# Will this change to a Trainium2 kernel pass its check?

The kernel runs 3 model parts in a row (bertl, olmo1, exaone) on the 8 cores of one Trainium2 chip. It is written with Tile and Bass and kept as a source tree under src/, which a build step joins into one file. The check builds it, runs it in the instruction-level simulator with the race detector on, and compares the outputs with a reference. The source before the change passes.

## The change

~~~diff
--- a/src/bertl/attend.py
+++ b/src/bertl/attend.py
@@ -1,6 +1,7 @@
 from src.bertl.flip import flip, target
 from src.common.base import ACT, ALU, BF, P, X
 from src.common.order import end
+from src.common.warm import fill
 UNITS = [(b, i, h) for b in range(2) for i in range(3) for h in range(2)]
 N = len(UNITS)
 def project(k, w, b, bank):
@@ -32,6 +33,7 @@
                 nc.tensor.wait_ge(out_ve.sem, 1 if u == 0 else 5)
                 nc.tensor.wait_ge(out_ac.sem, 1 if u == 0 else 3)
             e = slice(h * 64, h * 64 + 64)
+            fill(k, sbank[u % 3], 2)
             scored.up(nc.tensor.matmul(sbank[u % 3][:, 0:384], t[f"b_qt{b}"][e, i * P : (i + 1) * P], t[f"b_kt{b}"][e, :], start=True, stop=True))
         def turn(u):
             nc.tensor.wait_ge(scaled.sem, u + 1)
@@ -148,7 +150,7 @@
                 send_mix(0)
         send_mix(1)
         end(ends, made, t["b_wq"], t["b_wk"], t["b_wv"], t["b_xt0"], t["b_xt1"], *(t[f"b_x{i}"] for i in (3, 4, 5)))
-        end(ends, mixed, *(t[f"b_{n}{b}"] for n in ("qt", "kt", "v", "pT") for b in range(2)), t["ident"], t["b_p"])
+        end(ends, mixed, *(t[f"b_{n}{b}"] for n in ("qt", "kt", "v", "pT") for b in range(2)), t["ident"], t["zero"], t["b_p"])
         end(ends, out_ac, t["b_mix"], t["b_bk"], *k.bank)
         end(ends, out_ve, t["b_bq"], t["b_bv"])
         end(ends, by_ve, *k.bank)
--- a/src/bertl/loads.py
+++ b/src/bertl/loads.py
@@ -20,11 +20,11 @@
         at = pid * g.tok + (256 if n == "A" else 0)
         for q in range(g.parts):
             k.nc.sync.dma_start(out=t[f"b_xo{n}"][q * g.tok : (q + 1) * g.tok, :], in_=k.ins["bertl_x"][bass.ds(at, g.tok), q * g.width : (q + 1) * g.width])
+    vectors(k, ROWS[:3])
     k.stream.feed("b_wup", [(t["b_wup"], [(t["b_wup"][:], k.ins["bertl_w_up"][:, :].rearrange("(k p) c -> p k c", p=P))])])
     k.stream.feed("b_wdn", [(t["b_wdn"], [(t["b_wdn"][:], k.ins["bertl_w_down"][:, :].rearrange("(p j) c -> p j c", p=P))])])
-def vectors(k):
-    for r, v in ROWS:
-        for n, g in GROUPS:
-            for dst, src in spread(k.t[f"b_{r}{n}"], k.ins[f"bertl_{v}"], g):
-                k.nc.gpsimd.dma_start(out=dst, in_=src)
+def vectors(k, which):
+    k.stream.feed("b_rows", [(k.t[f"b_{r}{n}"], spread(k.t[f"b_{r}{n}"], k.ins[f"bertl_{v}"], g)) for n, g in GROUPS for r, v in which])
+def third(k):
+    vectors(k, ROWS[3:])
 
--- a/src/common/consts.py
+++ b/src/common/consts.py
@@ -11,6 +11,7 @@
     ("half", 2848, (P, 1), F32),
     ("eps5", 2880, (P, 2), F32),
     ("eps6", 2912, (P, 2), F32),
+    ("zero", 2944, (P, 1), BF),
 ]
 def table(first, last):
     return [(*row, first, last) for row in TABLE]
@@ -22,7 +23,7 @@
             nc.gpsimd.affine_select(t[name][:], t[name][:], pattern=[[-1, P]], compare_op=ALU.not_equal, fill=value, base=-s, channel_multiplier=1)
     def keep(name, pattern, op, value, base=0, mult=1):
         nc.gpsimd.affine_select(t[name][:], t[name][:], pattern=pattern, compare_op=op, fill=value, base=base, channel_multiplier=mult)
-    for name in ("ident", "causal", "swap", "mean2", "mean4", "eye16"):
+    for name in ("zero", "ident", "causal", "swap", "mean2", "mean4", "eye16"):
         fill(name, 0.0)
     fill("ones", 1.0)
     fill("own16", 1.0)
--- a/src/common/stream.py
+++ b/src/common/stream.py
@@ -10,7 +10,7 @@
             done = {}
             with self.k.tc.tile_critical(name=f"{name}{i}", done=done):
                 if gate and not i:
-                    queue.wait_ge(gate.sem, gate.past + gate.n + 1)
+                    queue.wait_ge(gate[0].sem, gate[0].past + gate[0].n + gate[1])
                 for tensor, parts in loads[i : i + RING]:
                     sem = self.sems[self.i % RING]
                     self.i += 1
--- /dev/null
+++ b/src/common/warm.py
@@ -0,0 +1,12 @@
+from src.common.base import P
+from src.common.order import end
+def fill(k, bank, n):
+    zero = k.t["zero"]
+    for _ in range(n):
+        ins = k.nc.tensor.matmul(bank[:], zero[:].to_broadcast([P, P]), zero[:].to_broadcast([P, 512]), start=True, stop=True, skip_group_check=True)
+    return ins
+def bridge(k, bank, n):
+    with k.section("warm") as ends:
+        k.pe[2].up(fill(k, k.bank[bank], n))
+        end(ends, k.pe[2], k.bank[bank], k.t["zero"])
+
--- a/src/olmo1/attend.py
+++ b/src/olmo1/attend.py
@@ -1,5 +1,6 @@
 from src.common.base import ACT, ALU, BF, P, X
 from src.common.order import end
+from src.common.warm import fill
 UNITS = [(h, i) for h in range(2) for i in range(4)]
 N = len(UNITS)
 def run(k):
@@ -19,6 +20,7 @@
             if u >= 3:
                 nc.tensor.wait_ge(exped.sem, u - 2)
             bank, m = sbank[u % 3], width(u)
+            fill(k, bank, 2)
             nc.tensor.matmul(bank[:, 0:m], t[f"o_q{h}"][:, i * P : m], t[f"o_k{h}"][:, 0:m], start=True, stop=False)
             scored.up(nc.tensor.matmul(bank[:, i * P : m], t["ident"][:], t["causal"][:], start=False, stop=True))
         def turn(u):
@@ -90,7 +92,7 @@
             if u == 6:
                 send_mix(0)
         send_mix(1)
-        end(ends, mixed, *(t[f"o_{n}{h}"] for n in "qk" for h in range(2)), t["o_v"], p, pT, t["ident"], t["causal"])
+        end(ends, mixed, *(t[f"o_{n}{h}"] for n in "qk" for h in range(2)), t["o_v"], p, pT, t["ident"], t["causal"], t["zero"])
         for h in range(2):
             end(ends, sent, t[f"o_mix{h}"], mbank[h], at=h + 1)
         end(ends, by_ve, *sbank, *tbank, sm)
--- a/src/olmo1/loads.py
+++ b/src/olmo1/loads.py
@@ -8,8 +8,8 @@
         k.stream.feed("o_cs", [(t[f"o_cs{i}"], [(t[f"o_cs{i}"][:, :, h * 64 : h * 64 + 64], src) for h in range(2)])])
     vecs = [(t["vecs"][16 * i : 16 * i + 16, :], I[n][:].rearrange("(k p) -> k p", p=P)) for i, n in enumerate(("olmo1_g_a", "exaone_g_a2", "exaone_g_m2"))]
     k.stream.feed("vecs", [(t["vecs"], vecs)])
-def projections(k):
-    k.stream.feed("o_raw", [(k.t[f"o_raw{n}"], [(k.t[f"o_raw{n}"][:], k.ins[f"olmo1_w_{n}"][:, :].rearrange("(k p) c -> p k c", p=P))]) for n in "qkv"])
+def projections(k, names):
+    k.stream.feed("o_raw", [(k.t[f"o_raw{n}"], [(k.t[f"o_raw{n}"][:], k.ins[f"olmo1_w_{n}"][:, :].rearrange("(k p) c -> p k c", p=P))]) for n in names])
 def output(k, lo, hi, gate=None):
     wo = k.ins["olmo1_w_o"]
     k.stream.feed(f"o_wo{lo}", [(k.t[f"o_wo{i}"], [(k.t[f"o_wo{i}"][:], wo[i * P : (i + 1) * P, :])]) for i in range(lo, hi)], gate=gate)
--- a/src/schedule.py
+++ b/src/schedule.py
@@ -5,6 +5,7 @@
 from src.common.base import BF
 from src.common.exchange import gather, meeting, scatter
 from src.common.first import Stores, to_first
+from src.common.warm import bridge
 from src.exaone import attend as e_attend, close as e_close, ffn as e_ffn, keys as e_keys, loads as e_loads, out as e_out
 from src.exaone import plan as e_plan, qkv as e_qkv
 from src.olmo1 import attend as o_attend, close as o_close, enter as o_enter, ffn as o_ffn, fold as o_fold, loads as o_loads, out as o_out
@@ -23,13 +24,16 @@
     t = k.t
     b_loads.first(k)
     consts.make(k.nc, t)
-    b_loads.vectors(k)
+    b_loads.second(k)
     o_loads.first(k)
-    b_loads.second(k)
-    o_loads.projections(k)
+    o_loads.projections(k, "qk")
+    b_loads.third(k)
+    o_loads.projections(k, "v")
+    bridge(k, 7, 8)
     b_flip.run(k)
     b_attend.run(k)
     o_tables.run(k)
+    bridge(k, 7, 10)
     with meeting(k, [t["b_got"]]) as m:
         scatter(m, 0, t["b_got"][:], t["b_mix"][:])
     o_fold.run(k, "q")
@@ -40,17 +44,18 @@
             gather(m, i, t[f"b_xg{n}"][:], t[f"b_x1t{n}"][:])
     o_fold.run(k, "k")
     o_fold.run(k, "v")
-    o_loads.output(k, 0, 8, gate=k.pe[0])
-    e_loads.past(k, "k")
+    bridge(k, 7, 16)
+    e_loads.past(k, "k", gate=(k.pe[0], 1))
+    o_loads.output(k, 0, 6)
     b_ffn.up(k, "A")
     with meeting(k, [t[f"b_yg{i}"] for i in range(3)]) as m:
         for i in range(2):
             b_ffn.down(k, "A", 4 * i, 4 * i + 4, t[f"b_yp{i}"])
             scatter(m, i, t[f"b_yg{i}"][:], t[f"b_yp{i}"][:])
         b_ffn.up(k, "B")
+        o_loads.hidden(k, "g", gate=(k.pe[1], 8))
         b_ffn.down(k, "B", 0, 8, t["b_yp2"])
         scatter(m, 2, t["b_yg2"][:], t["b_yp2"][:])
-    o_loads.hidden(k, "g", gate=k.pe[3])
     b_close.run(k, "A", ["b_yg0", "b_yg1"])
     with meeting(k, [t["o_ng"]]) as m:
         o_enter.run(k)
@@ -58,9 +63,10 @@
     b_close.run(k, "B", ["b_yg2"])
     o_enter.residual(k)
     e_keys.run(k)
+    bridge(k, 7, 10)
 def olmo1(k):
     t = k.t
-    o_loads.output(k, 8, 16, gate=k.pe[0])
+    o_loads.output(k, 6, 16, gate=(k.pe[0], 1))
     o_loads.hidden(k, "u")
     o_qkv.run(k)
     y0 = {n: k.nc.dram_tensor(f"y0{n}", [8, 128, g.width], BF) for n, g in GROUPS}
@@ -72,12 +78,14 @@
     with meeting(k, [t["o_got0"], t["o_got1"]]) as m:
         for h in range(2):
             scatter(m, h, t[f"o_got{h}"][:], t[f"o_mix{h}"][:])
+    bridge(k, 7, 12)
     o_out.project(k)
     with meeting(k, [t["o_hgA"], t["o_hgB"]]) as m:
         for i, n in enumerate("AB"):
             o_out.norm(k, n)
             gather(m, i, t[f"o_hg{n}"][:], t[f"o_ht{n}"][:])
-    o_loads.down(k, gate=k.pe[0])
+    bridge(k, 6, 14)
+    o_loads.down(k, gate=(k.pe[0], 1))
     e_loads.attention(k)
     e_loads.past(k, "v")
     o_ffn.gate_up(k, "A", 0, 16)
~~~

## Review

No result has been printed yet. The change adds warm-up matmuls into PSUM banks, a constant named zero, reordered weight loads and a new gate form. The question here is which files src/ holds, so that each definition can be found.

~~~text
$ wc -l src/*
    1 src/NAME
  155 src/bertl/attend.py
   27 src/bertl/close.py
    6 src/bertl/config.py
   42 src/bertl/ffn.py
   25 src/bertl/flip.py
   29 src/bertl/loads.py
   31 src/bertl/out.py
   35 src/bertl/plan.py
  206 src/build.py
   23 src/common/arena.py
   10 src/common/base.py
   40 src/common/consts.py
   15 src/common/exchange.py
   20 src/common/first.py
   31 src/common/order.py
   50 src/common/rows.py
   21 src/common/stream.py
   88 src/exaone/attend.py
   15 src/exaone/close.py
    2 src/exaone/config.py
   21 src/exaone/ffn.py
   25 src/exaone/keys.py
   16 src/exaone/loads.py
   54 src/exaone/out.py
   24 src/exaone/plan.py
   56 src/exaone/qkv.py
   22 src/main.py
   97 src/olmo1/attend.py
   17 src/olmo1/close.py
    4 src/olmo1/config.py
   25 src/olmo1/enter.py
   62 src/olmo1/ffn.py
   15 src/olmo1/fold.py
   23 src/olmo1/loads.py
   33 src/olmo1/out.py
   40 src/olmo1/plan.py
   70 src/olmo1/qkv.py
   21 src/olmo1/tables.py
  156 src/schedule.py
 1653 total
~~~

The listing gave 40 files, among them src/schedule.py at 156 lines and src/common/stream.py. The question here is in which order src/schedule.py runs the sections.

~~~text
$ cat -n src/schedule.py | sed -n '1,80p'
1	from src.bertl import attend as b_attend, close as b_close, ffn as b_ffn, flip as b_flip, loads as b_loads, out as b_out
2	from src.bertl import plan as b_plan
3	from src.bertl.config import GROUPS
4	from src.common import consts
5	from src.common.base import BF
6	from src.common.exchange import gather, meeting, scatter
7	from src.common.first import Stores, to_first
8	from src.exaone import attend as e_attend, close as e_close, ffn as e_ffn, keys as e_keys, loads as e_loads, out as e_out
9	from src.exaone import plan as e_plan, qkv as e_qkv
10	from src.olmo1 import attend as o_attend, close as o_close, enter as o_enter, ffn as o_ffn, fold as o_fold, loads as o_loads, out as o_out
11	from src.olmo1 import plan as o_plan, qkv as o_qkv, tables as o_tables
12	LIFE = ["start", "b_flip", "b_qkv", "b_attend", "b_out", "b_up", "b_down", "b_close", "o_enter", "e_keys", "o_qkv", "o_attend", "o_out"]
13	LIFE += ["o_ffnA", "o_closeA", "e_qkv", "e_attend", "e_flip", "e_mix", "o_upB", "e_out", "e_norm", "e_ffn", "o_downB", "o_closeB", "e_close", "end"]
14	def place(k, arena):
15	    for table in (consts.table("start", "end"), b_plan.table(), o_plan.table(), e_plan.table()):
16	        arena.place(table, LIFE)
17	def run(k):
18	    k.stores = Stores(k)
19	    bertl(k)
20	    olmo1(k)
21	    group_b(k)
22	def bertl(k):
23	    t = k.t
24	    b_loads.first(k)
25	    consts.make(k.nc, t)
26	    b_loads.vectors(k)
27	    o_loads.first(k)
28	    b_loads.second(k)
29	    o_loads.projections(k)
30	    b_flip.run(k)
31	    b_attend.run(k)
32	    o_tables.run(k)
33	    with meeting(k, [t["b_got"]]) as m:
34	        scatter(m, 0, t["b_got"][:], t["b_mix"][:])
35	    o_fold.run(k, "q")
36	    b_out.project(k)
37	    with meeting(k, [t["b_xgA"], t["b_xgB"]]) as m:
38	        for i, (n, g) in enumerate(GROUPS):
39	            b_out.norm(k, n, g)
40	            gather(m, i, t[f"b_xg{n}"][:], t[f"b_x1t{n}"][:])
41	    o_fold.run(k, "k")
42	    o_fold.run(k, "v")
43	    o_loads.output(k, 0, 8, gate=k.pe[0])
44	    e_loads.past(k, "k")
45	    b_ffn.up(k, "A")
46	    with meeting(k, [t[f"b_yg{i}"] for i in range(3)]) as m:
47	        for i in range(2):
48	            b_ffn.down(k, "A", 4 * i, 4 * i + 4, t[f"b_yp{i}"])
49	            scatter(m, i, t[f"b_yg{i}"][:], t[f"b_yp{i}"][:])
50	        b_ffn.up(k, "B")
51	        b_ffn.down(k, "B", 0, 8, t["b_yp2"])
52	        scatter(m, 2, t["b_yg2"][:], t["b_yp2"][:])
53	    o_loads.hidden(k, "g", gate=k.pe[3])
54	    b_close.run(k, "A", ["b_yg0", "b_yg1"])
55	    with meeting(k, [t["o_ng"]]) as m:
56	        o_enter.run(k)
57	        gather(m, 0, t["o_ng"][:], t["o_nt"][:])
58	    b_close.run(k, "B", ["b_yg2"])
59	    o_enter.residual(k)
60	    e_keys.run(k)
61	def olmo1(k):
62	    t = k.t
63	    o_loads.output(k, 8, 16, gate=k.pe[0])
64	    o_loads.hidden(k, "u")
65	    o_qkv.run(k)
66	    y0 = {n: k.nc.dram_tensor(f"y0{n}", [8, 128, g.width], BF) for n, g in GROUPS}
67	    with meeting(k, list(y0.values()), "first0") as m:
68	        for i, n in enumerate("AB"):
69	            to_first(k, m, i, y0[n][:, :, :], lambda r: [(y0[n][r, :, :], t[f"b_y0{n}"][:])])
70	    o_loads.gain(k)
71	    o_attend.run(k)
72	    with meeting(k, [t["o_got0"], t["o_got1"]]) as m:
73	        for h in range(2):
74	            scatter(m, h, t[f"o_got{h}"][:], t[f"o_mix{h}"][:])
75	    o_out.project(k)
76	    with meeting(k, [t["o_hgA"], t["o_hgB"]]) as m:
77	        for i, n in enumerate("AB"):
78	            o_out.norm(k, n)
79	            gather(m, i, t[f"o_hg{n}"][:], t[f"o_ht{n}"][:])
80	    o_loads.down(k, gate=k.pe[0])
~~~

Lines 1 to 80 showed the section order and the LIFE list, but not where k.pe and k.bank are set. The question here is how src/common/order.py defines pe and section, and how end attaches releases.

~~~text
$ cat -n src/common/order.py | sed -n '1,31p'
1	from contextlib import contextmanager
2	class Count:
3	    def __init__(self, tc, name):
4	        self.sem, self.n, self.past = tc.alloc_semaphore(name), 0, 0
5	    def up(self, ins, by=1):
6	        ins.then_inc(self.sem, by)
7	        self.n += by
8	        return self.n
9	class Kit:
10	    def __init__(self, tc, ins, outs):
11	        self.tc, self.nc, self.ins, self.outs = tc, tc.nc, ins, outs
12	        for name, n in (("pe", 4), ("ac", 4), ("ve", 5), ("po", 3)):
13	            setattr(self, name, [Count(tc, f"{name}{i}") for i in range(n)])
14	        self.counts = [*self.pe, *self.ac, *self.ve, *self.po]
15	        self.t = {}
16	    @contextmanager
17	    def section(self, name):
18	        for c in self.counts:
19	            c.past, c.n = c.past + c.n, 0
20	        ends, done = [], {}
21	        with self.tc.tile_critical(name=name, done=done):
22	            yield ends
23	            for c in self.counts:
24	                if c.n:
25	                    done[c.sem, c.n] = []
26	            for c, n, tensors in ends:
27	                done.setdefault((c.sem, n), []).extend(x[:] for x in tensors)
28	def end(ends, count, *tensors, at=None):
29	    ends.append((count, count.n if at is None else at, tensors))
30	def after(engine, count):
31	    engine.wait_ge(count.sem, count.n)
~~~

src/common/order.py lines 17 to 27 showed that a section adds n to past, zeroes n, and declares done counts with the tensors released. The question here is how src/common/stream.py computes the gate value, what RING is, and how its semaphores are shared.

~~~text
$ cat -n src/common/stream.py | sed -n '1,21p'
1	RING = 24
2	class Stream:
3	    def __init__(self, k):
4	        self.k, self.i = k, 0
5	        self.sems = [k.tc.alloc_semaphore(f"load{i}") for i in range(RING)]
6	    def feed(self, name, loads, queue=None, gate=None):
7	        nc = self.k.nc
8	        queue = queue or nc.sync
9	        for i in range(0, len(loads), RING):
10	            done = {}
11	            with self.k.tc.tile_critical(name=f"{name}{i}", done=done):
12	                if gate and not i:
13	                    queue.wait_ge(gate.sem, gate.past + gate.n + 1)
14	                for tensor, parts in loads[i : i + RING]:
15	                    sem = self.sems[self.i % RING]
16	                    self.i += 1
17	                    for dst, src in parts:
18	                        queue.dma_start(out=dst, in_=src).then_inc(sem, 16)
19	                    done[sem, 16 * len(parts)] = [tensor[:]]
20	def spread(dst, vec, g):
21	    return [(dst[q * g.tok : (q + 1) * g.tok, :], vec[q * g.width : (q + 1) * g.width].partition_broadcast(g.tok)) for q in range(g.parts)]
~~~

src/common/stream.py line 13 waits for the gate's past + n + 1, and line 15 rotates 24 load semaphores. src/common/order.py lines 12 to 14 did not show where bank is set. The question here is how src/common/arena.py lays out banks and SBUF offsets, and how it uses the first and last names of a table row.

~~~text
$ cat -n src/common/arena.py | sed -n '1,23p'
1	from src.common.base import BF, F32, P
2	KB = 1024
3	SIZE = 206 * KB
4	class Arena:
5	    def __init__(self, k, stack):
6	        self.k, nc = k, k.nc
7	        stack.enter_context(nc.sbuf_tensor("arena", [P, SIZE // 4], F32))
8	        self.base, self.placed = nc.sbuf_base - SIZE, []
9	        k.bank = [nc.alloc_psum_tensor(f"bank{i}", [P, 512], F32) for i in range(8)]
10	    def place(self, table, life):
11	        for name, at, shape, dtype, first, last in table:
12	            size = (2 if dtype == BF else 4) * _product(shape[1:])
13	            a, b = life.index(first), life.index(last)
14	            assert at % 32 == 0 and at + size <= SIZE and a <= b, name
15	            for other, lo, hi, c, d in self.placed:
16	                assert at >= hi or at + size <= lo or a > d or b < c, f"{name} meets {other}"
17	            self.placed.append((name, at, at + size, a, b))
18	            self.k.t[name] = self.k.nc.alloc_sbuf_tensor_at(name, list(shape), dtype, offset=self.base + at)
19	def _product(shape):
20	    n = 1
21	    for s in shape:
22	        n *= s
23	    return n
~~~

src/common/arena.py line 16 refuses two table rows that overlap both in bytes and in life, while how done works stayed open. The question here is what docs/ states about done= and relative counts.

~~~text
$ grep -rnE 'done=|`done`|done\[|counts? from|both count' docs
(library or docs, not printed)
~~~

The docs grep pointed to docs/trainium-docs/programming-models/02-tile.md lines 118 to 160, where values in done count from the entry of the section. The question here is what rules govern a section and its edges.

~~~text
$ cat -n docs/trainium-docs/programming-models/02-tile.md | sed -n '116,172p'
(library or docs, not printed)
~~~

The docs lines showed that, with done=, values count from the section's entry, that Tile holds an instruction of the body back until prior work on its tensors is done, and that the order of the body's instructions among themselves is the kernel's. Line 154 says that, with done=, two tensors which alloc_sbuf_tensor_at placed on shared bytes under different names are aliases, save one with an SBTensorHandle that the kernel built itself, and that in ordinary code and at the edges of a section accesses to aliases are ordered as if they overlapped in one tensor. The hazards are fill over unread banks, the pe[1] gate, load semaphore reuse, bridge waits and zero. The question here is what precedes fill in src/bertl/attend.py.

~~~text
$ cat -n src/bertl/attend.py | sed -n '1,80p'
1	from src.bertl.flip import flip, target
2	from src.common.base import ACT, ALU, BF, P, X
3	from src.common.order import end
4	UNITS = [(b, i, h) for b in range(2) for i in range(3) for h in range(2)]
5	N = len(UNITS)
6	def project(k, w, b, bank):
7	    for kt in range(8):
8	        ins = k.nc.tensor.matmul(bank[:, 0:384], k.t[f"b_w{w}"][:, kt, :], k.t[f"b_xt{b}"][:, kt, :], start=kt == 0, stop=kt == 7)
9	    return ins
10	def values(k, b, bank):
11	    for i in range(3):
12	        for kt in range(8):
13	            ins = k.nc.tensor.matmul(bank[:, i * P : (i + 1) * P], k.t[f"b_xt{b}"][:, kt, i * P : (i + 1) * P], k.t["b_wv"][:, kt, :], start=kt == 0, stop=kt == 7)
14	    return ins
15	def run(k):
16	    nc, t = k.nc, k.t
17	    scored, flipped, made, mixed = k.pe
18	    maxed, scaled, by_ve, out_ve, recip = k.ve
19	    exped, by_ac, out_ac, _ = k.ac
20	    sbank, tbank, mbank = [k.bank[i] for i in (2, 3, 4)], [k.bank[i] for i in (0, 7)], [k.bank[i] for i in (5, 6)]
21	    qbank, kbank = [k.bank[i] for i in (5, 6)], [k.bank[i] for i in (6, 5)]
22	    xbank = {3: k.bank[0], 4: k.bank[7], 5: k.bank[5]}
23	    sm = t["b_sm"]
24	    def evacuated(u):
25	        return (by_ve.sem, u // 2 + 1) if u % 2 else (by_ac.sem, u // 2 + 1)
26	    with k.section("b_attend") as ends:
27	        def score(u):
28	            b, i, h = UNITS[u]
29	            if u >= 3:
30	                nc.tensor.wait_ge(exped.sem, u - 2)
31	            if u in (0, 6):
32	                nc.tensor.wait_ge(out_ve.sem, 1 if u == 0 else 5)
33	                nc.tensor.wait_ge(out_ac.sem, 1 if u == 0 else 3)
34	            e = slice(h * 64, h * 64 + 64)
35	            scored.up(nc.tensor.matmul(sbank[u % 3][:, 0:384], t[f"b_qt{b}"][e, i * P : (i + 1) * P], t[f"b_kt{b}"][e, :], start=True, stop=True))
36	        def turn(u):
37	            nc.tensor.wait_ge(scaled.sem, u + 1)
38	            if u == 0:
39	                nc.tensor.wait_ge(out_ve.sem, 3)
40	            elif u == 1:
41	                nc.tensor.wait_ge(out_ac.sem, 2)
42	            else:
43	                nc.tensor.wait_ge(*evacuated(u - 2))
44	            bank = tbank[u % 2][:].bitcast(BF)
45	            for j in range(3):
46	                ins = nc.tensor.transpose(bank[:, j * P : (j + 1) * P], t["b_p"][:, u % 4, j * P : (j + 1) * P], t["ident"][:])
47	            flipped.up(ins)
48	        def mix(b):
49	            nc.tensor.wait_ge(out_ve.sem, 2 if b == 0 else 6)
50	            nc.tensor.wait_ge(*evacuated(6 * b + 4))
51	            nc.tensor.wait_ge(*evacuated(6 * b + 5))
52	            for h in range(2):
53	                e = slice(h * 64, h * 64 + 64)
54	                for j in range(3):
55	                    ins = nc.tensor.matmul(mbank[b][e, 0:384], t[f"b_v{b}"][:, j, e], t[f"b_pT{b}"][:, h, j, :], start=j == 0, stop=j == 2)
56	            mixed.up(ins)
57	        made.up(project(k, "q", 0, qbank[0]))
58	        made.up(project(k, "k", 0, kbank[0]))
59	        for u in range(3):
60	            score(u)
61	        made.up(values(k, 0, k.bank[1]))
62	        nc.tensor.wait_ge(out_ve.sem, 1)
63	        for i in (3, 4, 5):
64	            made.up(flip(k, i, xbank[i][:].bitcast(BF)))
65	        for u in range(N):
66	            turn(u)
67	            if u + 3 < N:
68	                score(u + 3)
69	            if u == 1:
70	                nc.tensor.wait_ge(out_ve.sem, 4)
71	                made.up(project(k, "q", 1, qbank[1]))
72	            if u == 2:
73	                made.up(project(k, "k", 1, kbank[1]))
74	            if u == 4:
75	                made.up(values(k, 1, k.bank[1]))
76	            if u == 8:
77	                mix(0)
78	        mix(1)
79	        def best(u):
80	            nc.vector.wait_ge(scored.sem, u + 1)
~~~

src/bertl/attend.py line 30 makes the tensor queue wait, from unit 3 on, for exped u - 2; the added fill would stand behind that wait and ahead of the matmul at line 35. The question here is whether lines 80 to 155 make exped follow every read of that score bank, and which counts release the banks and ident.

~~~text
$ cat -n src/bertl/attend.py | sed -n '79,155p'
79	        def best(u):
80	            nc.vector.wait_ge(scored.sem, u + 1)
81	            if u >= 4:
82	                nc.vector.wait_ge(exped.sem, u - 3)
83	            maxed.up(nc.vector.tensor_reduce(sm[:, u % 4, 0:1], sbank[u % 3][:, 0:384], X, ALU.max, negate=True))
84	        def scale(u):
85	            p, r = t["b_p"][:, u % 4, :], sm[:, u % 4, 2:3]
86	            nc.vector.wait_ge(exped.sem, u + 1)
87	            recip.up(nc.vector.reciprocal(r, sm[:, u % 4, 1:2]))
88	            nc.vector.wait_ge(recip.sem, u + 1)
89	            scaled.up(nc.vector.tensor_scalar(p, p, r, None, ALU.mult))
90	        def copy_ve(u):
91	            b, i, h = UNITS[u]
92	            nc.vector.wait_ge(flipped.sem, u + 1)
93	            by_ve.up(nc.vector.tensor_copy(t[f"b_pT{b}"][:, h, :, i * P : (i + 1) * P], tbank[u % 2][:].bitcast(BF)[:, 0:384].rearrange("p (j c) -> p j c", j=3)))
94	        def queries(b):
95	            nc.vector.wait_ge(made.sem, 7 if b else 1)
96	            out_ve.up(nc.vector.tensor_scalar(t[f"b_qt{b}"][:], qbank[b][:, 0:384], t["b_bq"][:], 0.125, ALU.add, ALU.mult))
97	        def keep_values(b):
98	            nc.vector.wait_ge(made.sem, 9 if b else 3)
99	            out_ve.up(nc.vector.tensor_tensor(t[f"b_v{b}"][:], k.bank[1][:, 0:384].rearrange("p (i c) -> p i c", i=3), t["b_bv"][:].unsqueeze(1).to_broadcast([P, 3, P]), ALU.add))
100	        def keep_x(engine, copy, count, i):
101	            engine.wait_ge(made.sem, i + 1)
102	            count.up(copy(target(k, i), xbank[i][:].bitcast(BF).rearrange("p (k c) -> p k c", k=8)))
103	        queries(0)
104	        for u in range(N + 2):
105	            if u < N:
106	                best(u)
107	            if 0 <= u - 1 < N:
108	                scale(u - 1)
109	            if u >= 2 and u % 2:
110	                copy_ve(u - 2)
111	            if u == 1:
112	                keep_values(0)
113	            if u == 2:
114	                keep_x(nc.vector, nc.vector.tensor_copy, out_ve, 3)
115	                keep_x(nc.vector, nc.vector.tensor_copy, out_ve, 5)
116	            if u == 4:
117	                queries(1)
118	            if u == 7:
119	                keep_values(1)
120	        def expo(u):
121	            nc.scalar.wait_ge(maxed.sem, u + 1)
122	            if u >= 4:
123	                nc.scalar.wait_ge(flipped.sem, u - 3)
124	            exped.up(nc.scalar.activation(t["b_p"][:, u % 4, :], sbank[u % 3][:, 0:384], ACT.Exp, bias=sm[:, u % 4, 0:1], scale=1.0, accum_out=sm[:, u % 4, 1:2]))
125	        def copy_ac(u):
126	            b, i, h = UNITS[u]
127	            nc.scalar.wait_ge(flipped.sem, u + 1)
128	            by_ac.up(nc.scalar.copy(t[f"b_pT{b}"][:, h, :, i * P : (i + 1) * P], tbank[u % 2][:].bitcast(BF)[:, 0:384].rearrange("p (j c) -> p j c", j=3)))
129	        def keys(b):
130	            nc.scalar.wait_ge(made.sem, 8 if b else 2)
131	            out_ac.up(nc.scalar.activation(t[f"b_kt{b}"][:], kbank[b][:, 0:384], ACT.Identity, bias=t["b_bk"][:], scale=1.0))
132	        def send_mix(b):
133	            nc.scalar.wait_ge(mixed.sem, b + 1)
134	            parts = ((0, 8, 64, 96, 0, 256), (0, 2, 0, 64, 256, 384)) if b == 0 else ((2, 8, 0, 64, 0, 384),)
135	            for s0, s1, c0, c1, lo, hi in parts:
136	                out_ac.up(nc.scalar.copy(t["b_mix"][:, s0:s1, c0:c1], mbank[b][:, lo:hi].rearrange("p (s c) -> p s c", s=s1 - s0)))
137	        keys(0)
138	        for u in range(N + 2):
139	            if u < N:
140	                expo(u)
141	            if u >= 2 and u % 2 == 0:
142	                copy_ac(u - 2)
143	            if u == 1:
144	                keep_x(nc.scalar, nc.scalar.copy, out_ac, 4)
145	            if u == 5:
146	                keys(1)
147	            if u == N - 1:
148	                send_mix(0)
149	        send_mix(1)
150	        end(ends, made, t["b_wq"], t["b_wk"], t["b_wv"], t["b_xt0"], t["b_xt1"], *(t[f"b_x{i}"] for i in (3, 4, 5)))
151	        end(ends, mixed, *(t[f"b_{n}{b}"] for n in ("qt", "kt", "v", "pT") for b in range(2)), t["ident"], t["b_p"])
152	        end(ends, out_ac, t["b_mix"], t["b_bk"], *k.bank)
153	        end(ends, out_ve, t["b_bq"], t["b_bv"])
154	        end(ends, by_ve, *k.bank)
155	        end(ends, scaled, t["b_p"], t["b_sm"])
~~~

src/bertl/attend.py line 83 reads a score bank before maxed, line 121 makes the exponential wait for maxed, and line 124 raises exped; with line 30 this orders the fill after both reads from unit 3 on. src/schedule.py lines 43, 53, 63 and 80 hold gates, and the change alters calls of o_loads.output and o_loads.hidden. The question here is which SBUF tables in src/olmo1/plan.py receive o_wo, o_wg and o_raw, with their offsets and lives.

~~~text
$ cat -n src/olmo1/plan.py | sed -n '1,40p'
1	from src.common.arena import KB
2	from src.common.base import BF, F32, P
3	def wo_life(i):
4	    return "b_qkv" if i < 3 else "b_out" if i < 12 else "b_up"
5	def table():
6	    rows = [(f"o_raw{n}", at * KB, (P, 16, 256), BF, "start", "b_up") for n, at in zip("qkv", (19, 27, 85))]
7	    rows += [("o_wf", 163 * KB, (P, 8, 768), BF, "b_out", "o_qkv"), ("o_fold", 175 * KB, (P, 4, 256), F32, "b_out", "b_up")]
8	    rows += [(f"o_cs{i}", (179 + i) * KB, (P, 4, P), BF, "start", "b_flip") for i in range(2)]
9	    rows += [("vecs", 181 * KB, (48, P), BF, "start", "b_flip"), ("cols", 205 * KB + 512, (P, 48), F32, "b_flip", "end")]
10	    rows += [("o_cst", 193 * KB, (P, 2, 512), BF, "b_flip", "o_qkv")]
11	    rows += [("o_n0", 96 * KB, (P, 512), BF, "b_close", "o_enter"), ("o_nt", 97 * KB, (P, 512), BF, "b_close", "o_enter")]
12	    rows += [("o_ng", 175 * KB, (P, 8, 512), BF, "o_enter", "o_qkv")]
13	    rows += [("o_rope", 183 * KB, (P, 4, 512), BF, "o_qkv", "o_qkv")]
14	    rows += [(f"o_{n}{h}", (187 + 2 * h + i) * KB, (P, 512), BF, "o_qkv", "o_attend") for h in range(2) for i, n in enumerate("qk")]
15	    rows += [("o_v", 191 * KB, (P, 4, 256), BF, "o_qkv", "o_attend")]
16	    rows += [("o_p", 183 * KB, (P, 4, 512), BF, "o_attend", "o_attend"), ("o_pT", 195 * KB, (P, 3, 512), BF, "o_attend", "o_attend")]
17	    rows += [(f"o_mix{h}", (198 + h) * KB, (P, 8, 64), BF, "o_attend", "o_out") for h in range(2)]
18	    rows += [(f"o_got{h}", (200 + h) * KB, (P, 8, 64), BF, "o_attend", "o_out") for h in range(2)]
19	    rows += [("o_sm", 205 * KB + 704, (P, 4, 4), F32, "o_attend", "o_attend"), ("o_st0", 205 * KB + 768, (P, 12), F32, "b_close", "o_enter")]
20	    rows += [(f"o_wo{i}", (99 + 4 * i) * KB, (P, 2048), BF, wo_life(i), "o_out") for i in range(16)]
21	    rows += [(f"o_wg{i}", (35 + 4 * i) * KB, (P, 2, 1024), BF, "b_close", "o_upB") for i in range(8)]
22	    rows += [(f"o_wu{i}", (67 + 4 * i) * KB, (P, 2, 1024), BF, "o_qkv", "o_upB") for i in range(8)]
23	    rows += [(f"o_wd{j}", (99 + 4 * j) * KB, (P, 2048), BF, "o_ffnA", "o_downB") for j in range(8)]
24	    rows += [("o_gm", 175 * KB, (P, 512), BF, "o_attend", "o_out"), ("o_hid", 131 * KB, (P, 8, 256), BF, "o_ffnA", "o_downB")]
25	    rows += [("o_u", 195 * KB, (P, 512), F32, "o_out", "o_out")]
26	    rows += [("o_sg", 163 * KB, (P, 2, 256), BF, "o_ffnA", "o_upB")]
27	    for i, n in enumerate("AB"):
28	        rows += [
29	            (f"o_yd{n}", (202 + i) * KB, (P, 512), BF, "o_enter", "o_out"),
30	            (f"o_x1{n}", (167 + 2 * i) * KB, (P, 512), F32, "o_out", "o_close" + n),
31	            (f"o_h2{n}", (171 + i) * KB, (P, 512), BF, "o_out", "o_out"),
32	            (f"o_ht{n}", (173 + i) * KB, (P, 512), BF, "o_out", "o_ffnA"),
33	            (f"o_hg{n}", (176 + 8 * i) * KB, (P, 8, 512), BF, "o_out", "o_ffnA" if n == "A" else "o_upB"),
34	            (f"o_st{n}", 205 * KB + 832 + 64 * i, (P, 12), F32, "o_out", "o_out"),
35	            (f"o_all{n}", (51 + 8 * i) * KB, (P, 8, 512), BF, "e_out", "end"),
36	            (f"o_y1{n}", (164 + i) * KB, (P, 512), BF, "o_close" + n, "end"),
37	        ]
38	    for i in range(2):
39	        rows += [(f"o_yp{i}", (135 + 4 * i) * KB, (P, 8, 256), BF, "o_ffnA", "o_closeB"), (f"o_yg{i}", (143 + 4 * i) * KB, (P, 8, 256), BF, "o_ffnA", "o_closeB")]
40	    return rows
~~~

The change gates the load of o_wg on eight increments of pe[1] while b_ffn.down follows it. The question here is which counts src/bertl/ffn.py raises on pe[1] in up and down, and what down waits for.

~~~text
$ cat -n src/bertl/ffn.py | sed -n '1,42p'
1	from src.bertl.config import A, B
2	from src.common.base import ACT, P
3	from src.common.order import end
4	def up(k, name):
5	    nc, t, g = k.nc, k.t, A if name == "A" else B
6	    made, done = k.pe[0], k.ac[0]
7	    xg, hid, n = t[f"b_xg{name}"], t[f"b_hid{name}"], 8 * g.tok
8	    with k.section(f"b_up{name}") as ends:
9	        for j in range(4):
10	            bank = k.bank[j]
11	            for kt in range(8):
12	                q, b = divmod(kt, g.width // P)
13	                at = b * P + q * g.tok
14	                ins = nc.tensor.matmul(bank[:, 0:n], t["b_wup"][:, kt, j::4], xg[:, :, at : at + g.tok], start=kt == 0, stop=kt == 7)
15	            made.up(ins)
16	            nc.scalar.wait_ge(made.sem, j + 1)
17	            done.up(nc.scalar.activation(hid[:, j, :], bank[:, 0:n], ACT.Gelu_apprx_tanh, bias=t["b_bup"][:, j : j + 1], scale=1.0))
18	        end(ends, made, xg, t["b_wup"])
19	        end(ends, done, hid, t["b_bup"], *k.bank[0:4])
20	def down(k, name, lo, hi, out):
21	    nc, t, g = k.nc, k.t, A if name == "A" else B
22	    made, by_ve, by_ac = k.pe[1], k.ve[0], k.ac[1]
23	    hid, n = t[f"b_hid{name}"], 8 * g.tok
24	    to = out[:].rearrange("p s (b c) -> p s b c", c=g.tok)
25	    with k.section(f"b_down{name}{lo}") as ends:
26	        for i, c in enumerate(range(lo, hi)):
27	            bank = k.bank[4 + i % 4]
28	            if i >= 4:
29	                nc.tensor.wait_ge(*((by_ve if i % 2 else by_ac).sem, (i - 4) // 2 + 1))
30	            for j in range(4):
31	                ins = nc.tensor.matmul(bank[:, 0:n], t["b_wdn"][:, j, c * P : (c + 1) * P], hid[:, j, :], start=j == 0, stop=j == 3)
32	            made.up(ins)
33	            src = bank[:, 0:n].rearrange("p (s c) -> p s c", s=8)
34	            if i % 2:
35	                nc.vector.wait_ge(made.sem, i + 1)
36	                by_ve.up(nc.vector.tensor_copy(to[:, :, i, :], src))
37	            else:
38	                nc.scalar.wait_ge(made.sem, i + 1)
39	                by_ac.up(nc.scalar.copy(to[:, :, i, :], src))
40	        end(ends, made, t["b_wdn"], hid)
41	        end(ends, by_ve, out, *k.bank[4:8])
42	        end(ends, by_ac, out, *k.bank[4:8])
~~~

src/bertl/ffn.py line 32 raises pe[1] once per matmul group, so down B, which reads b_wdn and hid, gives the eight counts of the gate; src/olmo1/plan.py line 21 puts o_wg from 35 KB with life from b_close. The question here is which b tensors share those bytes and until which stage.

~~~text
$ cat -n src/bertl/plan.py | sed -n '1,35p'
1	from src.bertl.config import GROUPS, ROWS
2	from src.common.arena import KB
3	from src.common.base import BF, F32, P
4	def table():
5	    rows = [(f"b_x{i}", (99 + 2 * i) * KB, (P, 1024), BF, "start", "b_flip") for i in range(6)]
6	    rows += [(f"b_xt{b}", (111 + 6 * b) * KB, (P, 8, 384), BF, "b_flip", "b_attend") for b in range(2)]
7	    rows += [(f"b_w{n}", (123 + 2 * i) * KB, (P, 8, P), BF, "start", "b_attend") for i, n in enumerate("qkv")]
8	    for b in range(2):
9	        rows += [(f"b_{n}t{b}", 129 * KB + 768 * (2 * i + b), (P, 384), BF, "b_qkv", "b_attend") for i, n in enumerate("qk")]
10	        rows += [(f"b_v{b}", 132 * KB + 768 * b, (P, 3, P), BF, "b_qkv", "b_attend")]
11	        rows += [(f"b_pT{b}", 136 * KB + 512 + 4608 * b, (P, 2, 3, 384), BF, "b_attend", "b_attend")]
12	    rows += [("b_p", 133 * KB + 512, (P, 4, 384), BF, "b_attend", "b_attend"), ("b_sm", 145 * KB + 512, (P, 4, 4), F32, "b_attend", "b_attend")]
13	    rows += [(f"b_wo{i}", (147 + 4 * i) * KB, (P, 2, 1024), BF, "start", "b_out") for i in range(4)]
14	    for i, (n, _) in enumerate(ROWS):
15	        rows += [(f"b_{n}A", (183 + i) * KB, (P, 512), BF, "start", "b_close"), (f"b_{n}B", 189 * KB + 512 * i, (P, 256), BF, "start", "b_close")]
16	    rows += [(f"b_b{n}", 192 * KB + 32 * i, (P, 4 if n == "up" else 1), F32, "start", "b_down") for i, n in enumerate(("q", "k", "up"))]
17	    rows += [("b_bv", 192 * KB + 256, (P, P), BF, "start", "b_attend")]
18	    rows += [("b_mix", 199 * KB + 512, (P, 8, 96), BF, "b_attend", "b_out"), ("b_got", 201 * KB, (P, 8, 96), BF, "b_attend", "b_out")]
19	    rows += [("b_wup", 35 * KB, (P, 8, 512), BF, "start", "b_down"), ("b_wdn", 43 * KB, (P, 4, 1024), BF, "start", "b_down")]
20	    for n, g in GROUPS:
21	        a = n == "A"
22	        size = g.width * 2
23	        rows += [
24	            (f"b_z{n}", (195 if a else 197) * KB, (P, g.width), F32, "b_out", "b_close"),
25	            (f"b_xo{n}", (198 if a else 199) * KB, (P, g.width), BF, "start", "b_out"),
26	            (f"b_xg{n}", (51 if a else 59) * KB, (P, 8, g.width), BF, "b_out", "b_down"),
27	            (f"b_hid{n}", (63 if a else 67) * KB, (P, 4, 8 * g.tok), BF, "b_up", "b_down"),
28	            (f"b_x1{n}", 93 * KB + (0 if a else 1024), (P, g.width), BF, "b_out", "b_close"),
29	            (f"b_x1t{n}", 94 * KB + (512 if a else 1536), (P, g.width), BF, "b_out", "b_up"),
30	            (f"b_st{n}", 98 * KB + (0 if a else 64), (P, 12), F32, "b_out", "b_close"),
31	            (f"b_y0{n}", 204 * KB + (0 if a else 1024), (P, g.width), BF, "b_close", "o_out"),
32	        ]
33	    rows += [(f"b_yp{i}", (69 + 4 * i) * KB, (P, 8, 256), BF, "b_down", "b_close") for i in range(3)]
34	    rows += [(f"b_yg{i}", (81 + 4 * i) * KB, (P, 8, 256), BF, "b_down", "b_close") for i in range(3)]
35	    return rows
~~~

src/bertl/plan.py line 19 puts b_wdn at 43 KB, 8 KB long (4 times 1024 values of 2 bytes), so o_wg2 at 43 KB and o_wg3 at 47 KB lie on it. The feed now precedes down B. The question here is whether the check meets the cycle between the gated load of o_wg2 and down B.

## Verdict

1. The change moves hidden "g" from behind the down B section to before it and gates the load on pe[1] at past + n + 8. src/bertl/ffn.py line 22 takes pe[1] and line 32 raises it once per matmul group, so the eighth count comes from the last matmul group of down B.
2. src/bertl/plan.py line 19 puts b_wdn at 43 to 51 KB. src/olmo1/plan.py line 21 puts o_wg2 at 43 KB and o_wg3 at 47 KB. Before, the load was traced after the last reader of b_wdn.
3. Now the load is traced first. src/common/arena.py line 18 places both by alloc_sbuf_tensor_at, and 02-tile.md lines 153 and 154 order such aliases at section edges. The matmul at src/bertl/ffn.py line 31 reads b_wdn, so it waits for the loads of o_wg2 and o_wg3. Those stand on the sync queue behind the gate (src/common/stream.py line 13), which waits for that matmul. This cycle weighs most: deadlock. The arena assertion compares LIFE names and does not see it.
4. Fill in the score banks of src/bertl/attend.py is ordered from unit 3 on: lines 30, 83, 121 and 124.
5. Zero at 2944 is free after eps6 (2912 + 8).
6. Open, weighed lower: other users of the bridge banks, and load semaphore reuse after the added row loads.

Forecast: deadlock.

## The check

~~~text
tile_stack_bertl_olmo1_exaone.py: 39 modules, 1511 lines
E   concourse.bass_interp.DeadlockException: Deadlock detected!
Core 6 deadlocked waiting for Sem102 (pe1), sem=20 is_ge 22 in I-8798
Core 6 deadlocked waiting for Sem102 (pe1), sem=20 is_ge 28 in I-8785
Core 6 deadlocked waiting for Sem102 (pe1), sem=20 is_ge 21 in I-8797
Core 6 deadlocked waiting for Sem138 (load21), sem=32 is_ge 48 in I-8796
Core 6 deadlocked waiting for Sem106 (ac1), sem=10 is_ge 14 in I-8806
(cores stuck: [0, 1, 2, 3, 4, 5, 6, 7]; every core's waits and its program are in check.log)
1 failed
~~~

## Finding the cause

The run deadlocked with pe1 at 20 awaiting 28 in I-8785 and load21 at 32 awaiting 48 in I-8796, which fits the forecast cycle. The question here is what check.log gives for I-8785 and I-8796, and whether the tensor named there is b_wdn.

~~~text
$ grep -rnE 'I-(8785|8786|8787|8788|8789|8795|8796|8797)\b' check.log
19: Core 6 deadlocked waiting for Sem102 (pe1), sem=20 is_ge 28 in instruction I-8785
20: Core 6 deadlocked waiting for Sem102 (pe1), sem=20 is_ge 21 in instruction I-8797
21: Core 6 deadlocked waiting for Sem138 (load21), sem=32 is_ge 48 in instruction I-8796
89: I-1408:  SP DMACopy no_sync_deps=[I-8785] wait:S[pe0]>=27 out=[dt.bfloat16@timed_kernel/o_wg0_216_set:[[2048, 128], [1024, 2], [1, 1024]]] in=[dt.bfloat16@olmo1_w_gate_set:[[1024, 128], [131072, 2], [1, 1024]]] queue=qSPDynamicHW mode=Copy oob_is_err=True cce_op=AluOpType.bypass single_packet=False ant_dge_precooke
91: I-8786:  SP EventSemaphore wait:S[load21]>=32  layer=timed_kernel
94: I-8788:  SP EventSemaphore wait:S[DMAHOSTGEN3_88]>=16  layer=timed_kernel
95: I-8789:  SP EventSemaphore wait:S[collective_1_88]>=16 wait:S[load23]>=48  layer=timed_kernel
114: I-1431: ACT TensorCopy no_sync_deps=[I-8797] wait:S[ac1]>=10 out=[dt.bfloat16@timed_kernel/b_yp2_169_set:[[2048, 128], [256, 8], [1, 32]]] in=[dt.float32@bank4_set:[[512, 128], [1, 256]]]  update:S[ac1]++1 layer=timed_kernel
364: Core 0 deadlocked waiting for Sem102 (pe1), sem=20 is_ge 28 in instruction I-8785
365: Core 0 deadlocked waiting for Sem102 (pe1), sem=20 is_ge 21 in instruction I-8797
366: Core 0 deadlocked waiting for Sem138 (load21), sem=32 is_ge 48 in instruction I-8796
434: I-1408:  SP DMACopy no_sync_deps=[I-8785] wait:S[pe0]>=27 out=[dt.bfloat16@timed_kernel/o_wg0_216_set:[[2048, 128], [1024, 2], [1, 1024]]] in=[dt.bfloat16@olmo1_w_gate_set:[[1024, 128], [131072, 2], [1, 1024]]] queue=qSPDynamicHW mode=Copy oob_is_err=True cce_op=AluOpType.bypass single_packet=False ant_dge_precook
436: I-8786:  SP EventSemaphore wait:S[load21]>=32  layer=timed_kernel
439: I-8788:  SP EventSemaphore wait:S[DMAHOSTGEN3_88]>=16  layer=timed_kernel
440: I-8789:  SP EventSemaphore wait:S[collective_1_88]>=16 wait:S[load23]>=48  layer=timed_kernel
500: I-1431: ACT TensorCopy no_sync_deps=[I-8797] wait:S[ac1]>=10 out=[dt.bfloat16@timed_kernel/b_yp2_169_set:[[2048, 128], [256, 8], [1, 32]]] in=[dt.float32@bank4_set:[[512, 128], [1, 256]]]  update:S[ac1]++1 layer=timed_kernel
1260: Core 2 deadlocked waiting for Sem102 (pe1), sem=20 is_ge 28 in instruction I-8785
1261: Core 2 deadlocked waiting for Sem102 (pe1), sem=20 is_ge 21 in instruction I-8797
1262: Core 2 deadlocked waiting for Sem138 (load21), sem=32 is_ge 48 in instruction I-8796
1330: I-1408:  SP DMACopy no_sync_deps=[I-8785] wait:S[pe0]>=27 out=[dt.bfloat16@timed_kernel/o_wg0_216_set:[[2048, 128], [1024, 2], [1, 1024]]] in=[dt.bfloat16@olmo1_w_gate_set:[[1024, 128], [131072, 2], [1, 1024]]] queue=qSPDynamicHW mode=Copy oob_is_err=True cce_op=AluOpType.bypass single_packet=False ant_dge_precoo
1332: I-8786:  SP EventSemaphore wait:S[load21]>=32  layer=timed_kernel
1335: I-8788:  SP EventSemaphore wait:S[DMAHOSTGEN3_88]>=16  layer=timed_kernel
1336: I-8789:  SP EventSemaphore wait:S[collective_1_88]>=16 wait:S[load23]>=48  layer=timed_kernel
[cut]
~~~

check.log shows I-8785 on SP waiting for pe1 at 28 ahead of o_wg0 in I-1408, and I-8796 waiting for load21 at 48; those lines do not name b_wdn. The question here is whether tracing the gated o_wg feed after down B removes the cycle and the check passes.

SP stands at I-8785 until pe1 reaches 28, ahead of the load of o_wg0 (I-1408). I-8796, likely on PE, waits until load21 reaches 48; that is likely the load of o_wg2. pe1 stays at 20, and the missing 8 are raised by down B at src/bertl/ffn.py line 32. The changed src/schedule.py feeds o_loads.hidden "g" before down B with gate (pe[1], 8). b_wdn (43 to 51 KB) shares bytes with o_wg2 and o_wg3, so Tile makes down B's reads wait for those loads, which stand behind a gate that waits for down B. ACT at pe1 21 is held up in turn. Traced after down B, pe[1].n is 8, so the gate for the same total of 28 needs an addition of 0.

~~~diff
--- a/src/schedule.py
+++ b/src/schedule.py
@@ -53,8 +53,8 @@
             b_ffn.down(k, "A", 4 * i, 4 * i + 4, t[f"b_yp{i}"])
             scatter(m, i, t[f"b_yg{i}"][:], t[f"b_yp{i}"][:])
         b_ffn.up(k, "B")
-        o_loads.hidden(k, "g", gate=(k.pe[1], 8))
         b_ffn.down(k, "B", 0, 8, t["b_yp2"])
+        o_loads.hidden(k, "g", gate=(k.pe[1], 0))
         scatter(m, 2, t["b_yg2"][:], t["b_yp2"][:])
     b_close.run(k, "A", ["b_yg0", "b_yg1"])
     with meeting(k, [t["o_ng"]]) as m:
~~~

The check will likely pass: down B no longer waits for o_wg2 and o_wg3, pe1 reaches 28, and the SP queue then starts the o_wg loads at the moment the change intended. The remaining risk is a later fault that the deadlock hid, in the bridges or in the load semaphores.

~~~text
tile_stack_bertl_olmo1_exaone.py: 39 modules, 1511 lines
Relative error of output 0 in the simulator: 3.488e-03
Relative error of output 1 in the simulator: 6.119e-03
Relative error of output 2 in the simulator: 9.056e-03
1 passed
~~~

The fix was run again with one part left out at a time (lines of the changed kernel):
- src/schedule.py:56: needed; without it: E   concourse.bass_interp.DeadlockException: Deadlock detected!
- src/schedule.py:58: needed; without it: E   concourse.bass_interp.WorkerFailure: Worker process crashed during simulation: 1 (exit code 1), 4 (exit code 1), 6 (exit code 1), 8 (exit code 1)

## Why

The change traced the o_wg feed ahead of down B in src/schedule.py, gated on pe[1] at past + n + 8; down B raises those eight counts at src/bertl/ffn.py line 32. In the failing run I-8785, ahead of SP's o_wg0 load, waited for pe1 at 28 with pe1 at 20, while I-8796 waited for load21 at 48. load21 likely stands for the load of o_wg2, whose bytes overlap b_wdn, which down B reads; the printed log lines do not name b_wdn, and no run isolates the overlap. With the feed traced behind down B and an addition of 0, the check passed; with the early feed left in beside it, the run deadlocked again.

Read before the verdict: src/schedule.py:1-80, src/common/order.py:1-31, src/common/stream.py:1-21, src/common/arena.py:1-23, docs/trainium-docs/programming-models/02-tile.md:116-172, src/bertl/attend.py:1-80, src/bertl/attend.py:79-155, src/olmo1/plan.py:1-40, src/bertl/ffn.py:1-42, src/bertl/plan.py:1-35.
